# Will this change to a Trainium2 kernel pass its check?

The kernel runs 3 model parts in a row (ditxl, bertb, codegen350) on the 8 cores of one Trainium2 chip. It is written with Tile and Bass and kept as a source tree under src/, which a build step joins into one file. The check builds it, runs it in the instruction-level simulator with the race detector on, and compares the outputs with a reference. The source before the change passes.

## The change

~~~diff
--- a/src/bertb/layer.py
+++ b/src/bertb/layer.py
@@ -5,7 +5,7 @@
 from src.codegen350 import loads as codegen, prep
 from src.ditxl import mlp as ditxl
 AF = mybir.ActivationFunctionType
-SENDS = 15
+SENDS = 14
 PE = "S0 S1 S2 S3 T0 S4 T1 S5 T2 X0 T3 T4 T5 X1"
 DVE = "S0 S1 S2 T0 S3 T1 S4 T2 S5 T3 X0 T4 T5 X1"
 def run(c):
@@ -21,7 +21,6 @@
     mlp.pool(c)
     prep.turn(c, c.pool, 0, c.s.ct_pool)
     prep.twice(c)
-    mlp.y_send(c)
     c.pool.wait_ge(c.s.tx, SENDS * c.pool.remote_dma_broadcast_local_sem_inc)
     prep.clear(c)
     qkv.pe(c)
--- a/src/codegen350/layer.py
+++ b/src/codegen350/layer.py
@@ -1,10 +1,12 @@
 from concourse import mybir
+from src.bertb import mlp as bertb
 from src.codegen350 import attn, loads, mlp, qkv
 from src.common.blocks import preload
 AF = mybir.ActivationFunctionType
 SENDS = 17
 def run(c):
     loads.rows(c)
+    bertb.y_send(c)
     mlp.send_parts(c)
     mlp.rows_pool(c)
     mlp.send_slice(c)
--- a/src/schedule.py
+++ b/src/schedule.py
@@ -4,7 +4,7 @@
 from src.codegen350.plan import PLAN as CODEGEN350
 from src.common import consts
 from src.common.arena import Arena
-from src.common.exchange import PER_SHARED
+from src.common.exchange import PER_SEND, PER_SHARED
 from src.common.order import Ctx, section
 from src.ditxl import layer as ditxl
 from src.ditxl.plan import PLAN as DITXL
@@ -14,13 +14,12 @@
     c = Ctx(tc, a, ins)
     with section(c, "ditxl"):
         ditxl.run(c)
-    late = [(c.s.rx_y, PER_SHARED, "dy_dram"), (c.s.rx_y1, PER_SHARED, "by_dram")]
-    with section(c, "bertb", late=late):
+    with section(c, "bertb", late=[(c.s.rx_y, PER_SHARED, "dy_dram"), (c.s.rx_x3, PER_SEND, "bxT3_all")]):
         bertb.run(c)
     y, by_owner = outs[0], a.made["dy_dram"][:, :].rearrange("(r h i) d -> h r i d", r=8, h=2)
     for half, lo in ((0, 384), (1, 0)):
         nc.sync.dma_start(out=y[lo : lo + 384, :].rearrange("(r i) d -> r i d", i=48), in_=by_owner[half])
-    with section(c, "codegen350"):
+    with section(c, "codegen350", late=[(c.s.rx_y1, PER_SHARED, "by_dram")]):
         codegen350.run(c)
     nc.sync.dma_start(out=outs[1][:, :], in_=a.made["by_dram"][:, :])
     nc.sync.dma_start(out=outs[2][:, :], in_=a["cy"][:])
~~~

## Review

The diff moves y_send from the pool program in src/bertb/layer.py into run in src/codegen350/layer.py and alters SENDS and late. What stands around that hunk, before and after the removed call, and on which engines?

~~~text
$ cat -n src/bertb/layer.py | sed -n '1,60p'
1	from concourse import mybir
2	from src.common.blocks import preload, warm
3	from src.common.order import steps
4	from src.bertb import attn, loads, mlp, proj, qkv
5	from src.codegen350 import loads as codegen, prep
6	from src.ditxl import mlp as ditxl
7	AF = mybir.ActivationFunctionType
8	SENDS = 15
9	PE = "S0 S1 S2 S3 T0 S4 T1 S5 T2 X0 T3 T4 T5 X1"
10	DVE = "S0 S1 S2 T0 S3 T1 S4 T2 S5 T3 X0 T4 T5 X1"
11	def run(c):
12	    loads.vectors(c)
13	    qkv.values_sp(c)
14	    loads.late(c)
15	    codegen.run(c)
16	    codegen.late(c)
17	    qkv.pool(c)
18	    ditxl.y_send(c)
19	    qkv.residual(c)
20	    proj.pool(c)
21	    mlp.pool(c)
22	    prep.turn(c, c.pool, 0, c.s.ct_pool)
23	    prep.twice(c)
24	    mlp.y_send(c)
25	    c.pool.wait_ge(c.s.tx, SENDS * c.pool.remote_dma_broadcast_local_sem_inc)
26	    prep.clear(c)
27	    qkv.pe(c)
28	    warm(c, 8, c.a["bw_qkv"][:, 0, 0, 0:512])
29	    steps(c, PE, {"S": attn.scores_pe, "T": attn.turn_pe, "X": attn.mix_pe})
30	    proj.pe(c)
31	    mlp.up_pe(c)
32	    mlp.down_pe(c)
33	    mlp.columns_pe(c)
34	    prep.keys_pe(c, range(prep.FILLS))
35	    warm(c, 6, c.a["ck"][:, 0, :, :].rearrange("p h f -> p (h f)"), bank=6)
36	    preload(c, AF.Exp)
37	    for m in range(6):
38	        attn.exp_act(c, m)
39	    preload(c, AF.Gelu_apprx_tanh)
40	    mlp.up_act(c)
41	    prep.keys_out(c, (0, 1, 2, 3, 4, 5, 6, 8, 10))
42	    qkv.dve(c)
43	    steps(c, DVE, {"S": attn.max_dve, "T": attn.turn_dve, "X": attn.mix_dve})
44	    proj.dve(c)
45	    mlp.up_dve(c)
46	    mlp.dve(c)
47	    prep.turn(c, c.dve, 1, c.s.ct_dve)
48	    prep.keys_out(c, prep.ON_DVE)
~~~

Line 24 sends y, line 25 waits on c.s.tx for all sends, and line 26 calls prep.clear; line 18 shows ditxl.y_send deferred in the same manner. From the removed call at line 24: what does mlp.y_send in src/bertb/mlp.py wait for, read and write, and what does mlp.pool do before it?

~~~text
$ cat -n src/bertb/mlp.py | sed -n '1,80p'
1	from concourse import mybir
2	from src.common import exchange, norms
3	from src.common.arena import BF
4	from src.common.blocks import by_tiles, transposes
5	from src.common.stream import landed
6	from src.bertb import proj
7	from src.bertb.config import D, EPS, HM, KT, MY_T, T
8	from src.bertb.loads import AT, parts
9	ALU, AF = mybir.AluOpType, mybir.ActivationFunctionType
10	WIDE = 8 * MY_T
11	OUT = ((6, slice(0, MY_T)), (7, slice(64, 64 + MY_T)))
12	def up_pe(c):
13	    for i in parts("up"):
14	        c.pe.wait_ge(*landed(c, i))
15	    c.pe.wait_ge(c.s.bp_dve, 5)
16	    for i in range(3):
17	        outs = [c.a.bank(3 + i)[:, MY_T * m : MY_T * m + MY_T] for m in range(8)]
18	        w = lambda m, k: c.a["bw_up"][:, k, 128 * (8 * i + m) : 128 * (8 * i + m) + 128]
19	        by_tiles(c.nc, outs, w, lambda m, k: c.a["bx1T"][:, MY_T * k : MY_T * k + MY_T], KT).then_inc(c.s.bu_pe, 1)
20	def up_dve(c):
21	    for i in range(3):
22	        c.dve.wait_ge(c.s.bu_pe, i + 1)
23	        bias = c.a["cols2"][:, 8 * i : 8 * i + 8].unsqueeze(2).to_broadcast([128, 8, MY_T])
24	        ps = c.a.bank(3 + i)[:, 0:WIDE]
25	        c.dve.tensor_tensor(ps.rearrange("p (m t) -> p m t", m=8), ps.rearrange("p (m t) -> p m t", m=8), bias, ALU.add).then_inc(c.s.bu_dve, 1)
26	def up_act(c):
27	    for i in range(3):
28	        c.act.wait_ge(c.s.bu_dve, i + 1)
29	        c.act.activation(c.a["bhidT"][:, WIDE * i : WIDE * i + WIDE], c.a.bank(3 + i)[:, 0:WIDE], AF.Gelu_apprx_tanh).then_inc(c.s.bu_act, 1)
30	def down_pe(c):
31	    for i in parts("down"):
32	        c.pe.wait_ge(*landed(c, i))
33	    c.pe.wait_ge(c.s.bu_act, 3)
34	    lhsTs = [c.a["bhidT"][:, MY_T * m : MY_T * m + MY_T] for m in range(HM)]
35	    proj.two_chunks(c, lhsTs, [c.a["bw_down"][:, m, :] for m in range(HM)], OUT).then_inc(c.s.bd_pe, 1)
36	def columns_pe(c):
37	    c.pe.wait_ge(c.s.bd_dve, 4)
38	    ins = [c.a["bxn"][:, 128 * k : 128 * k + 128] for k in range(KT)]
39	    transposes(c.nc, c.a.bank16(0)[:, 0 : KT * MY_T], ins, c.a["id_b"]).then_inc(c.s.bd_pe, 1)
40	def dve(c):
41	    a, s, v = c.a, c.s, c.dve
42	    v.wait_ge(s.bd_pe, 1)
43	    v.wait_ge(s.b_pool, 4)
44	    proj.add_rows(c, OUT, s.bd_dve, 1)
45	    for n in ("bgm", "bbm"):
46	        v.wait_ge(*landed(c, AT[n]))
47	    v.drain()
48	    v.scalar_tensor_tensor(a["bt"][:], a["bx1"][:], a["bmv"][:, 0:1], a["bgm"][:], op0=ALU.subtract, op1=ALU.mult)
49	    v.wait_ge(s.b_pool, 5)
50	    v.drain()
51	    v.scalar_tensor_tensor(a["by"][:], a["bt"][:], a["brstd"][:], a["bbm"][:], op0=ALU.mult, op1=ALU.add).then_inc(s.bd_dve, 1)
52	    v.drain()
53	    norms.stats(c.nc, a["by"][:], 256, a["bst"][:], a["bmv"][:], again=(0,)).then_inc(s.bd_dve, 1)
54	    v.wait_ge(s.b_pool, 6)
55	    norms.shift_scale(c.nc, a["bxn"][:], a["by"][:], a["bmv"][:, 0:1], a["brstd"][:]).then_inc(s.bd_dve, 1)
56	    v.wait_ge(s.bd_pe, 2)
57	    v.tensor_copy(a["bxT3"][:], a.bank16(0)[:, 0 : KT * MY_T]).then_inc(s.bd_dve, 1)
58	def pool(c):
59	    a, s, g = c.a, c.s, c.pool
60	    g.wait_ge(s.bd_dve, 1)
61	    norms.rstd(c, a["brstd"][:], a["bmv"][:, 1:2], EPS).then_inc(s.b_pool, 1)
62	    g.wait_ge(s.bd_dve, 3)
63	    norms.rstd(c, a["brstd"][:], a["bmv"][:, 1:2], EPS).then_inc(s.b_pool, 1)
64	    g.wait_ge(s.bd_dve, 5)
65	    exchange.gather(c, a["bxT3_all"][:], a["bxT3"][:], s.rx_x3)
66	def y_send(c):
67	    c.pool.wait_ge(c.s.rx_x3, exchange.PER_SEND)
68	    exchange.gather_rows(c, y_all(c)[:, :], c.a["by"][:], c.s.rx_y1)
69	def y_all(c):
70	    return c.a.dram("by_dram", (T, D), BF)
~~~

The same diff adds rx_x3 to the late list and moves rx_y1, the by_dram entry, to the section of codegen350. Which lines of src/ name these semaphores, the tx count, the late argument or the SENDS constants?

~~~text
$ grep -rnE 'rx_x3|rx_y1|rx_y\b|s\.tx\b|late=|\blate\b|SENDS|bxT3_all|by_dram|PER_SEND' src
src/ditxl/proj.py:19:    c.pe.wait_ge(s.rx_mix, 2 * exchange.PER_SEND)
src/ditxl/layer.py:8:SENDS = 10
src/ditxl/layer.py:36:    c.pool.wait_ge(c.s.tx, SENDS * c.pool.remote_dma_broadcast_local_sem_inc)
src/ditxl/mlp.py:26:        c.pe.wait_ge(rx, exchange.PER_SEND)
src/ditxl/mlp.py:88:    c.pe.wait_ge((c.s.rx_rs0, c.s.rx_rs1, c.s.rx_rs2)[i], exchange.PER_SEND)
src/ditxl/mlp.py:105:    exchange.gather_rows(c, y_all(c)[:, :], c.a["dy"][:], c.s.rx_y)
src/ditxl/mod.py:59:    v.wait_ge(rx, exchange.PER_SEND)
src/schedule.py:17:    late = [(c.s.rx_y, PER_SHARED, "dy_dram"), (c.s.rx_y1, PER_SHARED, "by_dram")]
src/schedule.py:18:    with section(c, "bertb", late=late):
src/schedule.py:25:    nc.sync.dma_start(out=outs[1][:, :], in_=a.made["by_dram"][:, :])
src/common/order.py:7:def section(c, name, late=()):
src/common/order.py:14:        late = {n: (sem, count) for sem, count, n in late}
src/common/order.py:15:        used = [t[:] for n, t in c.a.used.items() if n not in late] + [c.a.psum[:]]
src/common/order.py:18:        for n, key in late.items():
src/common/exchange.py:1:PER_SEND = 16
src/common/exchange.py:4:    return c.pool.remote_dma_broadcast_einops(out, src, rx, c.s.tx, **how)
src/bertb/layer.py:8:SENDS = 15
src/bertb/layer.py:14:    loads.late(c)
src/bertb/layer.py:16:    codegen.late(c)
src/bertb/layer.py:25:    c.pool.wait_ge(c.s.tx, SENDS * c.pool.remote_dma_broadcast_local_sem_inc)
src/bertb/mlp.py:65:    exchange.gather(c, a["bxT3_all"][:], a["bxT3"][:], s.rx_x3)
src/bertb/mlp.py:67:    c.pool.wait_ge(c.s.rx_x3, exchange.PER_SEND)
src/bertb/mlp.py:68:    exchange.gather_rows(c, y_all(c)[:, :], c.a["by"][:], c.s.rx_y1)
src/bertb/mlp.py:70:    return c.a.dram("by_dram", (T, D), BF)
src/bertb/attn.py:10:        c.pe.wait_ge(c.s.rx_k, exchange.PER_SEND)
src/bertb/plan.py:8:    "r4": [[("bxT3_all", (128, 8, KT * MY_T), BF)]],
src/bertb/loads.py:1:from src.common.exchange import PER_SEND
src/bertb/loads.py:16:    c.sp.wait_ge(c.s.rx_h2c, PER_SEND)
src/bertb/loads.py:23:def late(c):
src/bertb/loads.py:24:    c.sp.wait_ge(c.s.rx_k, PER_SEND)
src/bertb/qkv.py:65:    g.wait_ge(s.rx_k, exchange.PER_SEND)
src/codegen350/layer.py:5:SENDS = 17
src/codegen350/layer.py:11:    c.pool.wait_ge(c.s.tx, SENDS * c.pool.remote_dma_broadcast_local_sem_inc)
src/codegen350/mlp.py:46:    c.pe.wait_ge(c.s.rx_part, exchange.PER_SEND)
src/codegen350/mlp.py:63:    v.wait_ge(s.rx_sum, exchange.PER_SEND)
src/codegen350/mlp.py:73:    c.pool.wait_ge(c.s.rx_sum, exchange.PER_SEND)
src/codegen350/loads.py:2:from src.common.exchange import PER_SEND, PER_SHARED
src/codegen350/loads.py:24:def late(c):
src/codegen350/loads.py:26:    c.sp.wait_ge(c.s.rx_x3, PER_SEND)
src/codegen350/loads.py:32:    c.sp.wait_ge(c.s.rx_y1, PER_SHARED)
(43 lines in all)
~~~

src/bertb/mlp.py:66-68 shows y_send waiting on rx_x3 and then reading tile by into by_dram with rx_y1; line 65 gathers into bxT3_all. The grep shows section in src/common/order.py:7-18 holding late and used. Which tiles does a section boundary order, and what releases a late one?

~~~text
$ cat -n src/common/order.py | sed -n '1,60p'
1	from contextlib import contextmanager
2	def steps(c, order, table):
3	    for step in order.split():
4	        f = table[step[0]]
5	        f(c, int(step[1:])) if step[1:] else f(c)
6	@contextmanager
7	def section(c, name, late=()):
8	    done = {}
9	    c.a.used.clear()
10	    with c.tc.tile_critical(name=name, done=done):
11	        yield
12	        for n, engine in (("pe", c.pe), ("act", c.act), ("dve", c.dve), ("pool", c.pool)):
13	            engine.drain().then_inc(getattr(c.s, f"end_{name}_{n}"), 1)
14	        late = {n: (sem, count) for sem, count, n in late}
15	        used = [t[:] for n, t in c.a.used.items() if n not in late] + [c.a.psum[:]]
16	        for n in ("pe", "act", "dve", "pool"):
17	            done[getattr(c.s, f"end_{name}_{n}"), 1] = used
18	        for n, key in late.items():
19	            done[key] = [c.a.made[n][:]]
20	class Sems:
21	    def __init__(self, tc):
22	        self.__dict__["tc"] = tc
23	    def __getattr__(self, name):
24	        self.__dict__[name] = self.tc.alloc_semaphore(f"k_{name}", fresh=name.startswith("rx"))
25	        return self.__dict__[name]
26	class Ctx:
27	    def __init__(self, tc, arena, ins):
28	        self.tc, self.nc, self.a, self.x = tc, tc.nc, arena, ins
29	        self.pe, self.act, self.dve, self.pool, self.sp = tc.nc.tensor, tc.nc.scalar, tc.nc.vector, tc.nc.gpsimd, tc.nc.sync
30	        self.s = Sems(tc)
31	        self.ring = [getattr(self.s, f"load{i}") for i in range(24)]
~~~

Order.py:14-19 gives each used tile that is not late to four engine-end semaphores and a late one to its own semaphore. The earlier grep showed waits on rx_x3 and rx_y1 at src/codegen350/loads.py:26 and 32. Which functions hold these waits, and what do they load behind them?

~~~text
$ cat -n src/codegen350/loads.py | sed -n '1,60p'
1	from src.bertb.mlp import y_all
2	from src.common.exchange import PER_SEND, PER_SHARED
3	from src.common.stream import issue, issue_parts, names
4	from src.bertb.loads import LOADS as BEFORE
5	from src.codegen350.config import B, I, J
6	NAMES = ["cos", "sin", "wq", "wk", "wv", "k0", "k1", "k2", "k3", *names("up", 2), *names("down", 2), "bd", "o0", "o1", "v0", "v1", "v2", "v3"]
7	AT = {n: BEFORE + i for i, n in enumerate(NAMES)}
8	LOADS = BEFORE + len(NAMES)
9	def cache(c, name, out, past):
10	    for j in range(J):
11	        src = past[I * j : I * j + I].rearrange("b h (p s) e -> p (b h) (s e)", s=4)
12	        issue(c, AT[f"{name}{j}"], out[32 * j : 32 * j + 32].rearrange("p i h f -> p (i h) f"), src)
13	def run(c):
14	    a, x, s = c.a, c.x, c.s
15	    c.sp.wait_ge(s.bp_pe, 3)
16	    for n in ("cos", "sin"):
17	        issue(c, AT[n], a[f"c{n}"][:], x[f"codegen350_{n}"][0, :].partition_broadcast(128))
18	    for i, n in enumerate("qkv"):
19	        issue(c, AT[f"w{n}"], a["cw"][:, i, :, :], x[f"codegen350_w_{n}"][:, :].rearrange("(k p) c -> p k c", p=128))
20	    cache(c, "k", a["ck"], x["codegen350_k_past"])
21	    for n in ("up", "down"):
22	        issue_parts(c, AT, n, 2, a[f"cw_{n}"][:], x[f"codegen350_w_{n}"][:, :].rearrange("(k p) c -> p k c", p=128))
23	    issue(c, AT["bd"], a["cbd"][:], x["codegen350_b_down"][:].partition_broadcast(B))
24	def late(c):
25	    c.sp.wait_ge(c.s.bd_pe, 1)
26	    c.sp.wait_ge(c.s.rx_x3, PER_SEND)
27	    for i in (0, 1):
28	        src = c.x["codegen350_w_o"][:, :].rearrange("(h e) c -> e h c", h=2)
29	        issue(c, AT[f"o{i}"], c.a["cw_o"][64 * i : 64 * i + 64, :, :], src)
30	    cache(c, "v", c.a["cv"], c.x["codegen350_v_past"])
31	def rows(c):
32	    c.sp.wait_ge(c.s.rx_y1, PER_SHARED)
33	    c.sp.dma_start(out=c.a["crows"][:], in_=y_all(c)[288:384, :]).then_inc(c.s.cx_in, 16)
~~~

Loads.py:24-33 shows SP waiting on rx_x3 before cw_o and cv, and on rx_y1 before crows, both hazards for moved orders. Open: whether a later tile covers by before the moved send, the tx count, and whether pool reaches y_send. Where does the bertb plan place by, bxT3_all and their neighbours?

~~~text
$ grep -rnE . src/bertb/plan.py
1:from src.common.arena import BF, F32
2:from src.bertb.config import D, E, HEADS, HM, KT, MY_T
3:VECTORS = ("bbv", "bbo", "bga", "bba", "bbd", "bgm", "bbm")
4:PLAN = {
5:    "r1": [[("bw_up", (128, KT, HM * 128), BF)]],
6:    "r2": [[("bw_qkv", (128, 3, KT, D), BF)]],
7:    "r3": [[("bw_o", (128, KT, D), BF)]],
8:    "r4": [[("bxT3_all", (128, 8, KT * MY_T), BF)]],
9:    "r6": [[("bw_down", (128, HM, D), BF)]],
10:    "kt": [[
11:        ("bkT_all", (128, 8, KT * MY_T), BF), ("bv_all", (128, 3, HEADS, E + 1), BF),
12:        ("bp", (128, 6, 384), BF), ("bpT", (128, 6, 384), BF), ("bmix", (MY_T, D), BF),
13:    ]],
14:    "act": [[
15:        ("dy_stays", (128, 1152), BF),
16:        ("bxT", (128, KT * MY_T), BF), ("bqT", (128, KT, 64), BF), ("bkT", (128, KT * MY_T), BF), ("bv", (MY_T, HEADS, E + 1), BF),
17:        ("bnmax", (128, 6), F32), ("brinv", (MY_T, HEADS), F32), ("bmixT", (128, KT * MY_T), BF),
18:        ("bx1", (MY_T, D), F32), ("bt", (MY_T, D), F32), ("bxn", (MY_T, D), BF), ("bx1T", (128, KT * MY_T), BF), ("bhidT", (128, HM * MY_T), BF),
19:        ("bst", (MY_T, 24), F32), ("bmv", (MY_T, 2), F32), ("brstd", (MY_T, 1), F32),
20:        *((n, (MY_T, D), BF) for n in VECTORS),
21:        ("by", (MY_T, D), BF), ("bxT3", (128, KT * MY_T), BF),
22:    ]],
23:}
~~~

The bertb plan, lines 8, 14 and 21, puts bxT3_all in region r4 and by and bxT3 at the end of region act. Hazard: by is read after its section ends. From CODEGEN350 in the schedule hunk: which codegen350 tiles lie in act and r4, and does any cover the bytes of by?

~~~text
$ cat -n src/codegen350/plan.py | sed -n '1,50p'
1	from src.codegen350.config import B, D, GROUPS, HM, I, J, KT, TURNED
2	from src.common.arena import BF, F32
3	PLAN = {
4	    "r1": [[("ckT", (128, TURNED, 128), BF), ("crot", (128, 4, 32, 16), F32), ("cwq2", (128, 2, KT, 128), BF)]],
5	    "r2": [[("ck", (128, I, 2, 256), BF)]],
6	    "r3": [[("cw", (128, 3, KT, 128), BF), ("ccos", (128, 16), BF), ("csin", (128, 16), BF)]],
7	    "r4": [[("bxT3_stays", (128, 2304), BF), ("crows", (B, 768), BF), ("cbd", (B, D), BF)]],
8	    "r5": [[("cw_up", (128, KT, 512), BF), ("cw_down", (128, HM, D), BF), ("cw_o", (128, 2, D), BF)]],
9	    "r6": [[("cv", (128, I, 2, 256), BF)]],
10	    "act": [[
11	        ("chT", (128, KT, B), BF), 
12	        ("cqb", (128, 2, J, I, 2), BF), ("cprod", (128, J, 2, I), F32), ("cs", (128, GROUPS, 4), F32),
13	        ("cnmax", (GROUPS, J), F32), ("cnew", (GROUPS, J), F32), ("csum", (GROUPS, J), F32), ("crinv", (GROUPS, J), F32),
14	        ("cp", (GROUPS, 4, J, 32), BF), ("cpb", (128, 2, 2, J, GROUPS), BF), ("cnew_rows", (GROUPS, J, I), F32),
15	        ("cnew_v", (128, B), F32), ("cvn", (128, B), F32), ("cmixT", (128, 2, B), BF), ("chidT", (128, HM, B), BF), ("cpart", (B, 8, 128), BF),
16	        ("crecv", (B, 8, 128), BF), ("cslice", (B, 128), F32), ("call", (B, 8, 128), F32), 
17	        ("cx", (B, D), F32), ("cy", (B, D), BF),
18	    ]],
19	}
~~~

The codegen350 plan, lines 7 and 10-18, keeps bxT3_stays at the head of r4, but lists no stays tile for by in act. Offsets depend on how regions are laid out. From the Arena import in the schedule hunk: how are plan entries allocated, and when does asking for a codegen350 tile release the bertb ones?

~~~text
$ cat -n src/common/arena.py | sed -n '1,75p'
1	from concourse import mybir
2	BF, F32 = mybir.dt.bfloat16, mybir.dt.float32
3	SIZE = {BF: 2, F32: 4}
4	BANK = 512
5	FIRST = 16512
6	SIZES = {"const": 8192, "r1": 36864, "r2": 27648, "r3": 9216, "r4": 20736, "r5": 21888, "r6": 36864, "act": 30720, "kt": 20480}
7	REGIONS, _at = {}, FIRST
8	for _name, _bytes in SIZES.items():
9	    REGIONS[_name] = (_at, _bytes)
10	    _at += _bytes
11	class Arena:
12	    def __init__(self, nc, plans):
13	        self.nc, self.where, self.made, self.used = nc, {}, {}, {}
14	        for plan in plans:
15	            for region, tenants in plan.items():
16	                base, size = REGIONS[region]
17	                for tenant in tenants:
18	                    at = 0
19	                    for name, shape, dtype in tenant:
20	                        assert name not in self.where, name
21	                        self.where[name] = (base + at, shape, dtype)
22	                        n = SIZE[dtype]
23	                        for d in shape[1:]:
24	                            n *= d
25	                        at += -(-n // 32) * 32
26	                    assert at <= size, (region, [t[0] for t in tenant], at, size)
27	        slab = nc.alloc_sbuf_tensor("arena", [128, sum(SIZES.values()) // 2], BF)
28	        assert nc.sbuf_base <= FIRST + sum(SIZES.values()) + 32, (nc.sbuf_base, slab)
29	        self.psum = nc.alloc_psum_tensor("psum", [128, 8 * BANK], F32)
30	    def __getitem__(self, name):
31	        if name not in self.made:
32	            offset, shape, dtype = self.where[name]
33	            self.made[name] = self.nc.alloc_sbuf_tensor_at(name, list(shape), dtype, offset=offset)
34	        self.used[name] = self.made[name]
35	        return self.made[name]
36	    def dram(self, name, shape, dtype):
37	        if name not in self.made:
38	            self.made[name] = self.nc.dram_tensor(name, list(shape), dtype, addr_space="Shared")
39	        self.used[name] = self.made[name]
40	        return self.made[name]
41	    def bank(self, i, n=1):
42	        return self.psum[:, i * BANK : (i + n) * BANK]
43	    def bank16(self, i, n=1):
44	        return self.bank(i, n).bitcast(BF)
~~~

Arena.py:12-26 lays entries out by fixed offset inside a region, rounded up to 32 bytes, and never releases a tile; act starts at one base for every plan. Whether by survives thus turns on sizes. What values have B, I, J, GROUPS, KT, HM, D, HEADS and MY_T, named in the two printed plans, in src/?

~~~text
$ grep -rnE '^([A-Z_]+, )*(B|GROUPS|J|I|KT|HM|TURNED|D|T|MY_T|HEADS|E)(, [A-Z_]+)* = ' src
src/ditxl/config.py:1:T, D, HEADS, E = 768, 1152, 16, 72
src/ditxl/config.py:4:KT = D // 128
src/ditxl/config.py:7:MY_T = T // 8
src/bertb/config.py:1:T, D, HEADS, E = 384, 768, 12, 64
src/bertb/config.py:4:KT = D // 128
src/bertb/config.py:5:MY_T = T // 8
src/bertb/config.py:7:HM = 3072 // 128
src/codegen350/config.py:1:B, D, HEADS, E = 96, 1024, 16, 64
src/codegen350/config.py:3:J, I = 4, 24
src/codegen350/config.py:7:KT = D // 128
src/codegen350/config.py:9:HM = 4
src/codegen350/config.py:10:GROUPS = 2 * I
src/codegen350/config.py:11:TURNED = 2 * GROUPS
~~~

The sizes put by at act+27936 to 29472 (2304 for dy_stays, 14880 up to brstd, 10752 for seven vectors); codegen350's act tiles end at 23680, so none covers it. Still open: prep.clear, at src/bertb/layer.py:26, loses the rx_x3 wait ahead of it. What do clear, turn and twice write?

~~~text
$ cat -n src/codegen350/prep.py | sed -n '1,70p'
1	from concourse import mybir
2	from src.common.blocks import transposes
3	from src.common.stream import landed
4	from src.codegen350.config import I, J, TURNED
5	from src.codegen350.loads import AT
6	ALU = mybir.AluOpType
7	FILLS = TURNED // 8
8	BANKS = (1, 2, 3, 4)
9	ON_DVE = (7, 9, 11)
10	def turn(c, engine, which, sem):
11	    a = c.a
12	    for n in ("cos", "sin", "wk" if which else "wq"):
13	        engine.wait_ge(*landed(c, AT[n]))
14	    engine.wait_ge(c.s.bu_pe, 3)
15	    w = a["cw"][:, which].rearrange("p k (h e) -> p (k h) e", h=2)[:, :, 0:32].rearrange("p n (i two) -> p n i two", two=2)
16	    even, odd = w[:, :, :, 0], w[:, :, :, 1]
17	    cos, sin = (a[t][:].unsqueeze(1).to_broadcast([128, 16, 16]) for t in ("ccos", "csin"))
18	    t = a["crot"][:, :, 16 * which : 16 * which + 16]
19	    for i, (x, y) in enumerate(((even, cos), (odd, sin), (odd, cos), (even, sin))):
20	        engine.tensor_tensor(t[:, i], x, y, ALU.mult)
21	    engine.drain()
22	    engine.tensor_tensor(even, t[:, 0], t[:, 1], ALU.subtract)
23	    engine.tensor_tensor(odd, t[:, 2], t[:, 3], ALU.add).then_inc(sem, 1)
24	def twice(c):
25	    c.pool.drain()
26	    for h in (0, 1):
27	        for s in (0, 1):
28	            last = c.pool.tensor_copy(c.a["cwq2"][:, h, :, 64 * s : 64 * s + 64], c.a["cw"][:, 0, :, 64 * h : 64 * h + 64])
29	    last.then_inc(c.s.ct_pool, 1)
30	def clear(c):
31	    for t in ("cqb", "cpb", "cprod"):
32	        last = c.pool.memset(c.a[t][:], 0.0)
33	    last.then_inc(c.s.ct_pool, 1)
34	def done_with(c, n):
35	    return (c.s.ck_dve, ON_DVE.index(n) + 1) if n in ON_DVE else (c.s.ck_act, n + 1 - sum(m < n for m in ON_DVE))
36	def keys_pe(c, fills):
37	    for n in fills:
38	        if n == 0:
39	            for j in range(J):
40	                c.pe.wait_ge(*landed(c, AT[f"k{j}"]))
41	            c.pe.wait_ge(c.s.bu_act, 3)
42	        if n >= 4:
43	            c.pe.wait_ge(*done_with(c, n - 4))
44	        units = [divmod(u, 2) for u in range(8 * n, 8 * n + 8)]
45	        ins = [c.a["ck"][:, g % I, g // I, 128 * pair : 128 * pair + 128] for g, pair in units]
46	        transposes(c.nc, c.a.bank16(BANKS[n % 4]), ins, c.a["id_b"]).then_inc(c.s.ck_pe, 1)
47	def keys_out(c, fills):
48	    for n in fills:
49	        on_dve = n in ON_DVE
50	        (c.dve if on_dve else c.act).wait_ge(c.s.ck_pe, n + 1)
51	        out = c.a["ckT"][:, 8 * n : 8 * n + 8, :].rearrange("p g s -> p (g s)")
52	        (c.dve.tensor_copy if on_dve else c.act.copy)(out, c.a.bank16(BANKS[n % 4])).then_inc(c.s.ck_dve if on_dve else c.s.ck_act, 1)
~~~

Prep.clear zeroes cqb, cpb and cprod, act+1536 to 3072 and 4992 to 6528: over dy_stays (0 to 2304), bxT, bqT, bv (4224 to 5792), bnmax, brinv, bmixT and bx1, not by. From the diff's codegen350 hunk: what follows y_send on pool, and where is tx 17 awaited?

~~~text
$ cat -n src/codegen350/layer.py | sed -n '1,60p'
1	from concourse import mybir
2	from src.codegen350 import attn, loads, mlp, qkv
3	from src.common.blocks import preload
4	AF = mybir.ActivationFunctionType
5	SENDS = 17
6	def run(c):
7	    loads.rows(c)
8	    mlp.send_parts(c)
9	    mlp.rows_pool(c)
10	    mlp.send_slice(c)
11	    c.pool.wait_ge(c.s.tx, SENDS * c.pool.remote_dma_broadcast_local_sem_inc)
12	    qkv.pe(c)
13	    mlp.up_pe(c)
14	    attn.scores_pe(c)
15	    mlp.down_pe(c)
16	    attn.back_pe(c)
17	    attn.values_pe(c)
18	    mlp.heads_pe(c)
19	    mlp.sum_pe(c)
20	    qkv.rows(c, range(5, 8), True)
21	    qkv.act(c)
22	    mlp.up_act(c)
23	    preload(c, AF.Exp)
24	    attn.softmax_act(c)
25	    mlp.act(c)
26	    qkv.rows(c, range(5), False)
27	    qkv.dve(c)
28	    attn.softmax_dve(c)
29	    attn.values_dve(c)
30	    mlp.dve(c)
~~~

Codegen350/layer.py:8 and 10 send after the new y_send, line 11 waits tx 17, and qkv follows. Thus the old y_send and the new one both precede send_parts. Open: how many sends there are, which decides 14 against 15. Where are the exchange calls and definitions in src/?

~~~text
$ grep -rnE 'exchange\.[a-z_]+\(|remote_dma|def (gather|scatter|send|y_send|share)|return gather|return send|    gather|    send|PER_SHARED =' src
src/ditxl/proj.py:83:def send(c):
src/ditxl/proj.py:87:        exchange.gather(c, c.a["dh2_all"][:, :, at], c.a["dh2T"][:, at], rx)
src/ditxl/layer.py:36:    c.pool.wait_ge(c.s.tx, SENDS * c.pool.remote_dma_broadcast_local_sem_inc)
src/ditxl/mlp.py:67:        exchange.send(c, c.a["drecv"][:, :, at(ORDER[i])], c.a["dsend"][:, :, at(ORDER[i])], rx, rearrange="R (S p) t f -> S (p t) R f")
src/ditxl/mlp.py:103:def y_send(c):
src/ditxl/mlp.py:105:    exchange.gather_rows(c, y_all(c)[:, :], c.a["dy"][:], c.s.rx_y)
src/ditxl/attn.py:65:    exchange.all_to_all(c, c.a["dmix_all"][:, :, at], c.a["dmix"][:, :, at], c.s.rx_mix)
src/ditxl/mod.py:46:    exchange.gather(c, c.a["dmod_all"][:], c.a["dmod_part"][:, 0:18], c.s.rx_mod)
src/ditxl/mod.py:73:    exchange.gather(c, c.a["dmod_all2"][:], c.a["dmod_part"][:, 18:54], c.s.rx_mod2)
src/common/exchange.py:2:PER_SHARED = 32
src/common/exchange.py:3:def send(c, out, src, rx, **how):
src/common/exchange.py:4:    return c.pool.remote_dma_broadcast_einops(out, src, rx, c.s.tx, **how)
src/common/exchange.py:5:def gather(c, out, src, rx):
src/common/exchange.py:6:    return send(c, out, src, rx, repeat="R p f -> S p R f")
src/common/exchange.py:8:    return send(c, out, src, rx, rearrange="R p S f -> S p R f")
src/common/exchange.py:9:def gather_rows(c, out, src, rx):
src/common/exchange.py:10:    return send(c, out, src, rx, repeat="R p f -> S (R p) f")
src/bertb/layer.py:25:    c.pool.wait_ge(c.s.tx, SENDS * c.pool.remote_dma_broadcast_local_sem_inc)
src/bertb/mlp.py:65:    exchange.gather(c, a["bxT3_all"][:], a["bxT3"][:], s.rx_x3)
src/bertb/mlp.py:66:def y_send(c):
src/bertb/mlp.py:68:    exchange.gather_rows(c, y_all(c)[:, :], c.a["by"][:], c.s.rx_y1)
src/bertb/qkv.py:61:    exchange.gather(c, a["bkT_all"][:], a["bkT"][:], s.rx_k)
src/bertb/qkv.py:64:    exchange.gather_rows(c, v_all(c)[:, :], a["bv"][:].rearrange("p h e -> p (h e)"), s.rx_v)
src/codegen350/layer.py:11:    c.pool.wait_ge(c.s.tx, SENDS * c.pool.remote_dma_broadcast_local_sem_inc)
src/codegen350/mlp.py:65:def send_parts(c):
src/codegen350/mlp.py:68:    exchange.all_to_all(c, c.a["crecv"][:], c.a["cpart"][:], c.s.rx_part)
src/codegen350/mlp.py:69:def send_slice(c):
src/codegen350/mlp.py:71:    exchange.gather(c, c.a["call"][:], c.a["cslice"][:], c.s.rx_sum)
~~~

The grep shows one exchange.send behind each of gather, gather_rows and all_to_all calls: bertb issues dy, k, v and x3 after the 10 of ditxl, so 14, and y, parts and slice make 17. The tx waits keep covering each source that was already sent. Does the changed kernel pass the check?

## Verdict

1. The change moves bertb y_send from before the tx wait and prep.clear (bertb/layer.py:24-26) to codegen350, ahead of send_parts.
2. Memory of by: it lies at act+27936 to 29472 (bertb/plan.py:14-21). The act tiles of codegen350 end at act+23680 (codegen350/plan.py:10-18), and arena.py places by fixed offset. The late read is safe.
3. Count: 10 + dy + k + v + x3 = 14 at the bertb wait; + y + parts + slice = 17. Each wait equals the sends issued, so it still covers dy_stays and bv before clear zeroes cqb, cprod and cpb (prep.py:30-33).
4. Clear no longer follows pool's rx_x3 wait. It writes local bytes in act, while the remote target bxT3_all is in r4. Pool has already waited bd_dve 5 (bertb/mlp.py:64), behind bd_pe 2. In r4, bxT3_stays (4608 bytes) keeps crows and cbd off bxT3_all.
5. Peers: y_send waits rx_x3 before send_parts (mlp.py:67), as before, so crecv is not written early.
6. Deadlock: the wait on rx_y1 printed from src/ is in rows on SP (codegen350/loads.py:32); y_send is on pool and waits for rx_x3. The late entries follow: by_dram moves to the section that sends it, bxT3_all gets rx_x3.
7. Heaviest risk: Tile's handling of the late entry for rx_x3 and of by across sections. Tile's source was not read, so this is open; likely accepted, since dy is sent the same way across a section.

Forecast: passes.

## The check

~~~text
tile_stack_ditxl_bertb_codegen350.py: 37 modules, 1661 lines
Relative error of output 0 in the simulator: 2.482e-03
Relative error of output 1 in the simulator: 4.499e-03
Relative error of output 2 in the simulator: 6.048e-03
1 passed
~~~

## What the pass rests on

The changed kernel passed, as stated in the verdict; the run does not say why. Its safety rests most on the placement of by beyond every act tile of codegen350. If cqb is moved onto by's bytes and all other tiles keep their offsets, does the zeroing in prep.clear reach the row that y_send reads?

The moved y_send reads by after prep.clear, and the tx wait for 14 sends no longer covers that read. What protects by is its place at act+27936, above the end of codegen350's act tiles at 23680. The patch leaves a filler of 768 bytes where cqb was, adds 4992 bytes behind cy, and puts cqb at act+27936. Clear then zeroes the first half of by's rows on pool before y_send reads them. Before the change, y_send and tx 15 preceded clear, so the overlap would likely have been harmless.

~~~diff
--- a/src/codegen350/plan.py
+++ b/src/codegen350/plan.py
@@ -9,12 +9,12 @@
     "r6": [[("cv", (128, I, 2, 256), BF)]],
     "act": [[
         ("chT", (128, KT, B), BF), 
-        ("cqb", (128, 2, J, I, 2), BF), ("cprod", (128, J, 2, I), F32), ("cs", (128, GROUPS, 4), F32),
+        ("cgap0", (128, 384), BF), ("cprod", (128, J, 2, I), F32), ("cs", (128, GROUPS, 4), F32),
         ("cnmax", (GROUPS, J), F32), ("cnew", (GROUPS, J), F32), ("csum", (GROUPS, J), F32), ("crinv", (GROUPS, J), F32),
         ("cp", (GROUPS, 4, J, 32), BF), ("cpb", (128, 2, 2, J, GROUPS), BF), ("cnew_rows", (GROUPS, J, I), F32),
         ("cnew_v", (128, B), F32), ("cvn", (128, B), F32), ("cmixT", (128, 2, B), BF), ("chidT", (128, HM, B), BF), ("cpart", (B, 8, 128), BF),
         ("crecv", (B, 8, 128), BF), ("cslice", (B, 128), F32), ("call", (B, 8, 128), F32), 
-        ("cx", (B, D), F32), ("cy", (B, D), BF),
+        ("cx", (B, D), F32), ("cy", (B, D), BF), ("cgap1", (128, 1664), BF), ("cqb", (128, 2, J, I, 2), BF),
     ]],
 }
 
~~~

Likely a bad read: the remote send of by in y_send should find bytes last written through cqb and be reported as potentially conflicting with cqb. The memset and the send are both on pool, with the pool drain at the end of the bertb section (src/common/order.py:12-13) between them, so a race report is less likely.

~~~text
tile_stack_ditxl_bertb_codegen350.py: 37 modules, 1661 lines
Relative error of output 0 in the simulator: 2.482e-03
Relative error of output 1 in the simulator: 4.499e-03
Relative error of output 2 in the simulator: 6.048e-03
1 passed
~~~

The kernel passed, so the try did not answer the question: the filler of 1664 elements is 3328 bytes, not the 4992 stated, and cqb landed at act+27008 to 27776, short of by at 27936. With 2496 elements, cqb starts at 23680 + 4992 = 28672, inside by. Does the check then fail?

The moved y_send reads by after prep.clear. What protects by is its place at act+27936 to 29472, above the end of codegen350's act tiles at 23680. The patch keeps a filler of 768 bytes where cqb was, adds 2496 elements of 2 bytes behind cy, and so puts cqb at act+28672 to 29440, within the region of 30720. Clear then zeroes bytes 736 to 1504 of each row of by on pool before y_send reads it. The old order sent by first and waited for tx 15 before clear.

~~~diff
--- a/src/codegen350/plan.py
+++ b/src/codegen350/plan.py
@@ -9,12 +9,12 @@
     "r6": [[("cv", (128, I, 2, 256), BF)]],
     "act": [[
         ("chT", (128, KT, B), BF), 
-        ("cqb", (128, 2, J, I, 2), BF), ("cprod", (128, J, 2, I), F32), ("cs", (128, GROUPS, 4), F32),
+        ("cgap0", (128, 384), BF), ("cprod", (128, J, 2, I), F32), ("cs", (128, GROUPS, 4), F32),
         ("cnmax", (GROUPS, J), F32), ("cnew", (GROUPS, J), F32), ("csum", (GROUPS, J), F32), ("crinv", (GROUPS, J), F32),
         ("cp", (GROUPS, 4, J, 32), BF), ("cpb", (128, 2, 2, J, GROUPS), BF), ("cnew_rows", (GROUPS, J, I), F32),
         ("cnew_v", (128, B), F32), ("cvn", (128, B), F32), ("cmixT", (128, 2, B), BF), ("chidT", (128, HM, B), BF), ("cpart", (B, 8, 128), BF),
         ("crecv", (B, 8, 128), BF), ("cslice", (B, 128), F32), ("call", (B, 8, 128), F32), 
-        ("cx", (B, D), F32), ("cy", (B, D), BF),
+        ("cx", (B, D), F32), ("cy", (B, D), BF), ("cgap1", (128, 2496), BF), ("cqb", (128, 2, J, I, 2), BF),
     ]],
 }
 
~~~

Likely a bad read: the send of by in y_send should find bytes last written through cqb and be reported as potentially conflicting with it. If the send escapes that check, output 1 likely has wrong values.

~~~text
tile_stack_ditxl_bertb_codegen350.py: 37 modules, 1661 lines
E   concourse.bass_interp.WorkerFailure: Worker process crashed during simulation: 2 (exit code 1), 5 (exit code 1)
E   Worker 2 raised RuntimeError: Attempt to read data for sbuf tensor timed_kernel/by_2530 (id: 114) accessed memory that's potentially conflicting with
E     - timed_kernel/cqb_1821 (debug: Some(OpDebugInfo(OpDebugInfoData { op_name: None, tensorizer_id: None, filename: Some("tile_stack_ditxl_bertb_codegen350.py"), lineno: Some(87), bass_funcname: Some("common_arena__Arena.__getitem__"), kernel_name: Some("test_tile_stack_ditxl_bertb_codegen350:timed_kernel"), 
E    [len(self.mem_ids) = 133]
E   caused by RuntimeError: in instruction I-2578: OpDebugInfo(OpDebugInfoData { op_name: None, tensorizer_id: None, filename: Some("tile_stack_ditxl_bertb_codegen350.py"), lineno: Some(156), bass_funcname: Some("common_exchange__send"), kernel_name: Some("test_tile_stack_ditxl_bertb_codegen350:timed_kernel"), 
E   (The other workers' errors are in this exception's `raised`, and on stderr.)
1 failed
~~~

## Why

The moved y_send reads by after prep.clear has zeroed cqb, cpb and cprod, and the plans keep these apart: by starts at act+27936, while codegen350's act tiles end at act+23680 (src/bertb/plan.py, src/codegen350/plan.py). The second try put cqb at act+28672 to 29440, inside by, and the send's read of by met bytes of cqb. That bears out the placement; the runs do not isolate the SENDS count of 14 or the new late entries. The first try slipped in its filler: 1664 elements are 3328 bytes, not 4992, so cqb ended at act+27776, short of by. In these runs the kernel held while the tiles that clear zeroes lay off by, and with by sent after clear it failed once cqb lay on it.

Read before the verdict: src/bertb/layer.py:1-60, src/bertb/mlp.py:1-80, src/common/order.py:1-60, src/codegen350/loads.py:1-60, src/codegen350/plan.py:1-50, src/common/arena.py:1-75, src/codegen350/prep.py:1-70, src/codegen350/layer.py:1-60.
